# Will this change to a Trainium2 kernel pass its check?

The kernel runs 4 model parts in a row (falcon, t5enc, olmo, t5dec) on the 8 cores of one Trainium2 chip. It is written with Tile and Bass and kept as a source tree under src/, which a build step joins into one file. The check builds it, runs it in the instruction-level simulator with the race detector on, and compares the outputs with a reference. The source before the change passes.

## The change

~~~diff
--- a/src/common/columns.py
+++ b/src/common/columns.py
@@ -41,13 +41,6 @@
     scale = k.put("scale", [P, sums.shape[-1]], F32)
     norms.inverse_root(k, scale[:], sums[:], 1.0 / D, eps, slice(0, P))
     return scale
-def full_scale(k, x, bank, eps):
-    n = x.shape[-1]
-    sq = k.put("squared", [P, KT, n], BF)
-    k.act.activation(out=sq[:], in_=x, func=ACT.Square)
-    out = k.arena.bank(bank, [P, n], F32)
-    accumulate(k, out[:], [(k.consts.ones[:], sq[:, kt, :]) for kt in range(KT)])
-    return root(k, out, eps)
 def scaled(k, out, x, scale, parts=((0, 3), (3, 6), (11, 16), (6, 11))):
     for lo, hi in parts:
         engine = k.pool if hi == KT else k.dve
--- a/src/common/exchange.py
+++ b/src/common/exchange.py
@@ -1,12 +1,16 @@
 from contextlib import contextmanager
-from src.common.dims import BF, CORES, GROUP, KT, OWN, P, SHARE
+from src.common.dims import BF, CORES, GROUP, KT, OWN, P, PAIR, SHARE
+REPEAT = dict(repeat="R p f -> S p R f")
+STACK = dict(repeat="R p f -> S (R p) f")
 class Gathered:
-    def __init__(self, tile):
-        self.tile = tile
+    def __init__(self, tile, blocks=PAIR):
+        self.tile, self.count, self.part = tile, blocks, (tile[:], REPEAT)
+    def _view(self):
+        return self.tile[:].rearrange("p r (k j t) -> p r k j t", k=KT, t=SHARE)
     def moving(self, kt):
-        return self.tile[:].rearrange("p r (k j t) -> p r k j t", k=KT, t=SHARE)[:, :, kt].rearrange("p r j t -> p j r t")
+        return self._view()[:, :, kt].rearrange("p r j t -> p j r t")
     def blocks(self, j):
-        return self.tile[:].rearrange("p r (k j t) -> p r k j t", k=KT, t=SHARE)[:, :, :, j].rearrange("p r k t -> p k r t")
+        return self._view()[:, :, :, j].rearrange("p r k t -> p k r t")
 def travel(k, lane, moves, pattern):
     counted = not k.stage.startswith("d_")
     with k.tc.collective(replica_groups=GROUP, shared_outs=[dst for dst, _ in moves], sems=len(moves) + counted, stream=lane) as cc:
@@ -29,8 +33,6 @@
 OWNERS = dict(rearrange="R (S t) f -> S (R t) f", sizes={"t": SHARE})
 def scatter_rows(k, dst, src):
     travel(k, lane(k), [(dst, src)], OWNERS)
-REPEAT = dict(repeat="R p f -> S p R f")
-STACK = dict(repeat="R p f -> S (R p) f")
 @contextmanager
 def joint(k, parts, key="rows", apart=False):
     counted, n = not k.stage.startswith("d_"), len(parts)
--- a/src/common/plan.py
+++ b/src/common/plan.py
@@ -16,7 +16,7 @@
         offset += int(size * KB)
     return out
 def heads(when, size, offset):
-    return {name: at((offset + i * size * KB, size, when)) for i, name in enumerate(("qt", "kt", "v"))}
+    return {name: at((offset + int(i * size * KB), size, when)) for i, name in enumerate(("qt", "kt", "v"))}
 SPOTS = {
     "ident": always(CONST, 256),
     "sel": always(CONST + 256, 128),
--- a/src/common/publish.py
+++ b/src/common/publish.py
@@ -48,14 +48,17 @@
                     dst = out[block * P : (block + 1) * P, n * WIDE : (n + 1) * WIDE].rearrange("(r t) c -> r t c", t=SHARE)
                     k.sp.dma_start(out=dst, in_=every[:, i, at : at + SHARE, :])
     on_first(k, store)
-def activations(k, x, out, blocks):
+def activations(k, y, out, blocks):
     flips = k.ring(k.banks[-2:])
     for b in blocks:
-        row = k.put(f"orow{b}", [P, D], BF)
+        row, natural = k.put(f"orow{b}", [P, D], BF), k.put("nat", [P, KT, P], BF, skip=b * KT * P * 2)
+        for half in range(2):
+            tiles = slice(half * 8, half * 8 + 8)
+            k.copy(natural[:, tiles].rearrange("p k (r t) -> p k r t", r=CORES), y.blocks(b)[:, tiles])
         for half in range(2):
             flat = flips.next([P, KT // 2, P], BF)
             for i in range(KT // 2):
-                k.pe.transpose(out=flat[:, i, :], in_=x[:, half * 8 + i, b * P : (b + 1) * P], identity=k.consts.ident[:])
+                k.pe.transpose(out=flat[:, i, :], in_=natural[:, half * 8 + i, :], identity=k.consts.ident[:])
             k.copy(row[:, half * (D // 2) : (half + 1) * (D // 2)].rearrange("p (k c) -> p k c", c=P), flat[:])
         on_first(k, lambda: k.sp.dma_start(out=out[b * P : (b + 1) * P, :], in_=row[:]))
         yield busy(1.1)
--- a/src/olmo/layer.py
+++ b/src/olmo/layer.py
@@ -4,7 +4,7 @@
 from src.common.parts import OLMO
 from src.common.plan import HIGH
 from src.olmo import attn, mlp, qkv
-def main(k, x, before, vecs, late, later, memory):
+def main(k, x, before, vecs, late, later, memory, gain_next):
     k = k.at("o_in", HIGH, "main")
     xt = yield from as_is(k, x[OLMO.first], OLMO.first)
     k.quiet.remove("t5enc")
@@ -15,6 +15,6 @@
     x1t = yield from attn.steps(k.at("o_attn", HIGH), xt, heads, vecs["g_a2"])
     yield join(before.up)
     yield fork(Side(publish.rows(k, x, OLMO, k.outs[1], "y1_main"), True))
-    y = yield from mlp.steps(k.at("o_mlp", HIGH), x1t, vecs["g_m2"], before, late, later, memory)
+    y = yield from mlp.steps(k.at("o_mlp", HIGH), x1t, vecs["g_m2"], before, late, later, memory, gain_next)
     return y
 
--- a/src/olmo/mlp.py
+++ b/src/olmo/mlp.py
@@ -1,21 +1,24 @@
-from src.common import norms
-from src.common.chains import fork, until
-from src.common.dims import ACT, ALU, BF, CORES, KT, P
+from concourse import bass
+from src.common import flip, norms
+from src.common.chains import busy, fork, idle, until
+from src.common.dims import ACT, ALU, BF, CORES, D, F32, KT, OWN, P, SHARE, WIDE
+from src.common.exchange import Gathered, joint
 from src.common.glu import Glu
 from src.common.partial import keep_in
 from src.common.parts import OLMO
+from src.common.proj import accumulate
 from src.common.stream import Runs
 from src.olmo import config as c
-def steps(k, x1, gain, before, late, later, memory):
+def steps(k, x1, gain, before, late, later, memory, gain_next):
     total = before.x1
     weights = *(Runs(k.stream, f"olmo.{name}", c.RUN) for name in ("w_gate", "w_up")), None
-    normed = norms.Normed(k, total, OLMO, norms.rms_norm, c.EPS, gain, natural=True)
-    mlp = Glu(k, ACT.Silu, c.TILES, lambda q: x1, OLMO, "hid", keep_in(k, total), weights, normed.chains.get)
+    mlp = Glu(k, ACT.Silu, c.TILES, lambda q: x1, OLMO, "hid", keep_in(k, total), weights)
     used = lambda m: m % 2 and k.stream.done(f"olmo.w_gate{m // 2}", f"olmo.w_up{m // 2}")
     for i, step in enumerate(mlp.up(used)):
         yield step
         if i == 1:
             late(k)
+            own = own_tokens(k, x1)
     norms.warm(k)
     memory.start()
     yield fork(memory.chain)
@@ -24,14 +27,36 @@
     k.quiet.append("olmo")
     yield from mlp.down()
     k.stream.done("olmo.w_down")
-    yield until(normed.done(OLMO.first))
-    k.quiet.remove("olmo")
-    return added(k, x1.all(), normed.tiles[OLMO.first])
-def added(k, x1t, ht):
-    y = k.at("d_in").put("xt", [P, KT, c.TOKENS], BF)
-    natural = lambda t, b: t[:, :, b * P : (b + 1) * P].rearrange("p k (r t) -> p k r t", r=CORES)
-    for b in range(c.BLOCKS):
-        for engine, tiles in ((k.dve, slice(0, 12)), (k.pool, slice(12, KT))):
-            engine.tensor_tensor(out=natural(y, b)[:, tiles], in0=natural(x1t, b)[:, tiles], in1=ht.blocks(b)[:, tiles], op=ALU.add)
-    return y
+    there, q = k.at("d_in"), OLMO.first
+    h, y = Gathered(there.put("h", [P, CORES, KT * SHARE], BF), 1), Gathered(there.put("xt", [P, CORES, KT * OWN], BF))
+    with joint(k, [h.part, y.part]) as send:
+        k.quiet.remove("olmo")
+        yield until(mlp.rows.done)
+        xn = k.put("xn", [P, WIDE], BF, skip=q * WIDE * 2)
+        norms.rms_norm(k, total[q], xn, q, c.EPS)
+        yield idle(norms.NORM, True)
+        rows = flip.pair_to_channels(k, xn, q, gain, natural=True)
+        k.dve.tensor_tensor(out=rows[:], in0=rows[:], in1=own[:], op=ALU.add)
+        yield from send_normed(k, rows, gain_next, lambda src: send(0, src))
+        send(1, rows[:].rearrange("p k i -> p (k i)"))
+    yield idle(norms.GATHER - 1.0)
+    return h, y
+def own_tokens(k, x1):
+    own = k.put("last", [P, KT, OWN], BF)
+    view = x1.tile[:].rearrange("p r (m j s) -> p (r m) j s", m=2, s=P)
+    for j in range(c.BLOCKS):
+        k.act.dma_start(out=own[:, :, j * SHARE : (j + 1) * SHARE], in_=view[:, :, j, bass.ds(k.shared["me"] * SHARE, SHARE)], allow_slow_non_contiguous=True)
+    return own
+def send_normed(k, rows, gain, send):
+    x = rows[:, :, 0:SHARE]
+    sq, h, part = k.put("last", [P, KT, SHARE], BF, skip=1024), k.put("last", [P, KT, SHARE], BF, skip=1536), k.put("last", [P, KT, SHARE], F32, skip=2048)
+    k.act.activation(out=sq[:], in_=x, func=ACT.Square)
+    k.dve.tensor_tensor(out=part[:], in0=x, in1=gain[:].unsqueeze(2).to_broadcast([P, KT, SHARE]), op=ALU.mult)
+    yield idle(1.0, True)
+    sums, scale = k.arena.bank(k.banks[2], [P, SHARE], F32), k.put("stat", [P, SHARE], F32, skip=1344)
+    accumulate(k, sums[:], [(k.consts.ones[:], sq[:, kt, :]) for kt in range(KT)])
+    norms.inverse_root(k, scale[:], sums[:], 1.0 / D, c.EPS, slice(0, P))
+    k.dve.tensor_tensor(out=h[:], in0=part[:], in1=scale[:].unsqueeze(1).to_broadcast([P, KT, SHARE]), op=ALU.mult)
+    yield busy(0.5, True)
+    send(h[:].rearrange("p k t -> p (k t)"))
 
--- a/src/olmo/plan.py
+++ b/src/olmo/plan.py
@@ -20,7 +20,7 @@
     "x1own": at((QKV, 1, "o_out o_out")),
     "gate": at((WORK + 36 * KB, 4, "o_mlp o_mlp")),
     "hid": at((QKV, 4, "o_mlp o_mlp")),
-    "ht": at((HT + 8 * KB, 8, "o_mlp o_mlp")),
+    "last": at((QKV + 9 * KB, 3, "o_mlp o_mlp")),
 }
 ATTENTION = AttentionBanks((4, 5), (6,), 7, ())
 
--- a/src/schedule.py
+++ b/src/schedule.py
@@ -62,6 +62,6 @@
     normed, y, tail = yield from falcon.main(k, state, soon, in_qkv, in_falcon, entry)
     y, tail = yield from t5enc.main(k, normed, y, tail, flat, vecs["enc"], in_t5enc)
     kept = memory.Memory(k.at("d_in", LOW))
-    y = yield from olmo.main(k, y, tail, vecs["olmo"], in_olmo, in_decoder, kept)
-    yield from t5dec.main(k, y, vecs["dec"], kept.chain, lambda here, loads: send(here, "t5dec", loads))
+    h, y = yield from olmo.main(k, y, tail, vecs["olmo"], in_olmo, in_decoder, kept, vecs["dec"]["g_a"])
+    yield from t5dec.main(k, h, y, vecs["dec"], kept.chain, lambda here, loads: send(here, "t5dec", loads))
 
--- a/src/t5dec/attn.py
+++ b/src/t5dec/attn.py
@@ -1,24 +1,32 @@
+from concourse import bass
 from src.common import columns
 from src.common.attention import Attention
 from src.common.chains import busy, idle
-from src.common.dims import ALU, BF, F32, HEADS_DIM, KT, P
+from src.common.dims import ALU, BF, CORES, F32, HEADS_DIM, KT, P
 from src.common.exchange import joint
 from src.common.plan import HIGH
 from src.t5dec import config as c
 N = c.TOKENS
-def heads_of(k, name, h, spot, scale):
+def own_tiles(k, spot, y):
+    own = k.put(spot, [P, 2, N], BF)
+    view = y.blocks(0)[:, bass.ds(k.shared["me"] * 2, 2)]
+    for m in range(2):
+        k.act.dma_start(out=own[:, m, :].rearrange("p (r t) -> p r t", r=CORES), in_=view[:, m], allow_slow_non_contiguous=True)
+    return own
+def heads_of(k, name, moving, spot, scale):
     out, banks = k.put(spot, [P, 2, N], BF), k.ring()
     for m in range(2):
         psum = banks.next([P, N], F32)
-        cost = columns.project(k, k.stream.use("t5dec." + name), lambda kt: h[:, kt, :], psum[:], m)
+        cost = columns.project(k, k.stream.use("t5dec." + name), moving, psum[:], m)
         k.dve.tensor_scalar(out=out[:, m, :], in0=psum[:], scalar1=scale, scalar2=None, op0=ALU.mult)
         yield busy(cost)
     return out
-def values(k, h):
-    v, w, out = k.put("v", [P, 1, HEADS_DIM], BF), k.stream.use("t5dec.w_v"), k.ring(HIGH[2:]).next([P, HEADS_DIM], F32)
-    for kt in range(KT):
-        k.pe.matmul(out[:], lhsT=h[:, kt, :], rhs=w.part(kt, 0, HEADS_DIM), start=kt == 0, stop=kt == KT - 1)
-    k.copy(v[:, 0, :], out[:])
+def values(k, moving):
+    vt = yield from heads_of(k, "w_v", moving, "vt", 1.0)
+    v, flat = k.put("v", [P, 1, HEADS_DIM], BF), k.arena.bank(HIGH[3], [P, 2, P], BF)
+    for m in range(2):
+        k.pe.transpose(out=flat[:, m, :], in_=vt[:, m, :], identity=k.consts.ident[:])
+    k.copy(v[:, 0, :].rearrange("p (m t) -> p m t", m=2), flat[:])
     return v
 def attend(k, name, banks, q, keys, v, key_blocks, band, x, x1, gain, late=None):
     mixt, own = k.put("mixt", [P, 2, N], BF), k.put("own", [P, 2, N], BF)
--- a/src/t5dec/layer.py
+++ b/src/t5dec/layer.py
@@ -6,27 +6,19 @@
 from src.t5dec import attn, plan
 from src.t5dec import config as c
 N = c.TOKENS
-def main(k, y, vecs, memories, loads):
-    k = k.at("d_in", HIGH, "main")
-    x = y[:, :, 0:N]
-    x_own = columns.own_tiles(k, "own2", x)
-    h, gains = k.put("h", [P, KT, N], BF), vecs["g_a"][:].unsqueeze(2).to_broadcast([P, KT, N])
-    k.dve.tensor_tensor(out=h[:], in0=x, in1=gains, op=ALU.mult)
-    scale = columns.full_scale(k, x, HIGH[3], c.EPS)
-    yield busy(1.1)
-    columns.scaled(k, h, h, scale)
-    k = k.at("d_self", HIGH)
-    q = yield from attn.heads_of(k, "w_q", h, "qt", c.SCALE)
-    keys = yield from attn.heads_of(k, "w_k", h, "kt", 1.0)
-    v = attn.values(k, h)
-    yield busy(2.1)
+def main(k, h, y, vecs, memories, loads):
+    k = k.at("d_self", HIGH, "main")
+    x_own = attn.own_tiles(k, "own2", y)
+    q = yield from attn.heads_of(k, "w_q", h.moving, "qt", c.SCALE)
+    keys = yield from attn.heads_of(k, "w_k", h.moving, "kt", 1.0)
+    v = yield from attn.values(k, h.moving)
     k.stream.done("t5dec.w_q", "t5dec.w_k", "t5dec.w_v")
     x1 = k.put("own2", [P, 2, N], F32, skip=512)
     h = yield from attn.attend(k, "w_o", plan.ONE_BLOCK, q, keys, v, 1, lambda h, qb: k.consts.causal[:, P:], x_own, x1, vecs["g_c"])
     k.shared["y2"] = Side(publish.activations(k.at("d_cross", LOW), y, k.outs[2], range(2)))
     k.stream.done("t5dec.w_o")
     k = k.at("d_cross", HIGH)
-    q = yield from attn.heads_of(k, "w_cq", h, "qt", c.SCALE)
+    q = yield from attn.heads_of(k, "w_cq", lambda kt: h[:, kt, :], "qt", c.SCALE)
     k.stream.done("t5dec.w_cq")
     yield join(memories)
     loads(k, c.cross_loads(k.ins))
--- a/src/t5dec/plan.py
+++ b/src/t5dec/plan.py
@@ -9,7 +9,9 @@
     "mrow4": at((QKV + 12 * KB, 4, "d_in d_self")),
     "memt": at((WORK + 36 * KB, 4, "d_in d_self")),
     "mkey": at((WORK + 40 * KB, 1, "d_in d_self")),
-    **heads("d_self d_cross", 1, QKV + 9 * KB),
+    **heads("d_self d_cross", 0.5, QKV + 9 * KB),
+    "vt": at((QKV + 10 * KB + 512, 0.5, "d_self d_self")),
+    "nat": at((HT + 8 * KB, 8, "d_cross d_cross")),
     **{name: low + high for (name, low), high in zip(attention("d_self d_self", HT + 8 * KB, 128).items(), attention("d_cross d_cross").values())},
     "xt": at((HT + 24 * KB, 8, "d_in d_mlp")),
     "h": at((WORK + 24 * KB, 4, "d_in d_mlp")),
~~~

## Review

The diff moves the final OLMO norm, residual add and the T5 decoder's first norm into a per-core computation followed by a joint exchange. Where does the common plan in src/common/plan.py place its constants, regions and shared tiles such as "xn" and "stat", and how does at() express lifetimes?

~~~text
$ cat -n src/common/plan.py | sed -n '1,55p'
1	KB = 1024
2	STAGES = (
3	    "start f_in f_qkv f_attn f_out f_mlp e_in e_qkv e_attn e_out e_mlp "
4	    "o_in o_qkv o_attn o_out o_mlp d_in d_self d_cross d_mlp"
5	).split()
6	CONST, ROWS, CROSS, HT, QKV, WORK, Y, STREAM, TOP = (n * KB for n in (0, 6, 26, 34, 66, 82, 123, 147, 207))
7	def at(*places):
8	    return [(offset, int(size * KB), *when.split()) for offset, size, when in places]
9	def always(offset, size):
10	    return [(offset, size, "start", "d_mlp")]
11	def attention(when, offset=WORK, keys=1024):
12	    sizes = {"s": keys // 128, "p": keys / 256, "pt": keys / 256, "mix": 1, "qpad": 2, "mixt": max(keys / 256, 0.5)}
13	    out = {}
14	    for name, size in sizes.items():
15	        out[name] = at((offset, size, when))
16	        offset += int(size * KB)
17	    return out
18	def heads(when, size, offset):
19	    return {name: at((offset + i * size * KB, size, when)) for i, name in enumerate(("qt", "kt", "v"))}
20	SPOTS = {
21	    "ident": always(CONST, 256),
22	    "sel": always(CONST + 256, 128),
23	    "norm": always(CONST + 384, 512),
24	    "pick": always(CONST + 2304, 128),
25	    "ones": always(CONST + 2432, 256),
26	    "causal": always(CONST + 2688, 512),
27	    "eps": always(CONST + 3200, 32),
28	    "vecs": always(CONST + 3232, 992),
29	    "onesf": always(CONST + 4224, 512),
30	    "stat": always(CONST + 4736, 1408),
31	    "x": at((ROWS, 8, "start d_mlp")),
32	    "xn": at((ROWS + 8 * KB, 4, "start o_mlp")),
33	    "hown": at((ROWS + 12 * KB, 4, "start o_mlp")),
34	    "yrow": at((ROWS + 16 * KB, 4, "start d_mlp")),
35	    "ysend": at((Y + 16 * KB, 8, "start d_mlp")),
36	    "ysend2": at((CROSS, 8, "start e_out")),
37	    "yrecv": at((Y, 16, "f_attn d_mlp")),
38	    "stream": always(STREAM, TOP - STREAM),
39	}
40	def merged(*tables):
41	    spots = {}
42	    for table in tables:
43	        for name, places in table.items():
44	            spots.setdefault(name, []).extend(places)
45	    order = {s: i for i, s in enumerate(STAGES)}
46	    live = [(name, o, o + n, order[a], order[b]) for name, places in spots.items() for o, n, a, b in places]
47	    for i, (name, lo, hi, a, b) in enumerate(live):
48	        assert lo % 32 == 0 and hi <= TOP and a <= b, name
49	        for other, lo2, hi2, a2, b2 in live[:i]:
50	            assert hi <= lo2 or hi2 <= lo or b < a2 or b2 < a, f"{name} and {other} share bytes"
51	    return spots
52	LOW, HIGH = (0, 1, 2, 3), (4, 5, 6, 7)
53	class AttentionBanks:
54	    def __init__(self, scores, probs, mix, proj):
55	        self.scores, self.probs, self.mix, self.proj = scores, probs, mix, proj
~~~

In src/common/exchange.py the diff moves REPEAT and STACK and gives Gathered a part. Who increments and who waits in travel and joint, and what does joint do on entry and at send?

~~~text
$ cat -n src/common/exchange.py | sed -n '1,47p'
1	from contextlib import contextmanager
2	from src.common.dims import BF, CORES, GROUP, KT, OWN, P, SHARE
3	class Gathered:
4	    def __init__(self, tile):
5	        self.tile = tile
6	    def moving(self, kt):
7	        return self.tile[:].rearrange("p r (k j t) -> p r k j t", k=KT, t=SHARE)[:, :, kt].rearrange("p r j t -> p j r t")
8	    def blocks(self, j):
9	        return self.tile[:].rearrange("p r (k j t) -> p r k j t", k=KT, t=SHARE)[:, :, :, j].rearrange("p r k t -> p k r t")
10	def travel(k, lane, moves, pattern):
11	    counted = not k.stage.startswith("d_")
12	    with k.tc.collective(replica_groups=GROUP, shared_outs=[dst for dst, _ in moves], sems=len(moves) + counted, stream=lane) as cc:
13	        left = dict(local_sem=cc.sems[-1]) if counted else {}
14	        incs = [cc.remote_dma_broadcast_einops(dst, src, remote_sem=sem, **pattern, **left) for sem, (dst, src) in zip(cc.sems, moves)]
15	        if counted:
16	            cc.wait_inc(cc.sems[-1], len(moves) * k.pool.remote_dma_broadcast_local_sem_inc, acquire_for_writing=[src for _, src in moves])
17	        for sem, inc, (dst, _) in zip(cc.sems, incs, moves):
18	            cc.wait_inc(sem, inc, acquire=[dst])
19	LANES = 4
20	def lane(k):
21	    k.lanes[0] += 1
22	    return k.channel, k.lanes[0] % LANES
23	def gather_pair(k, spot, skip, hown):
24	    tile = k.put(spot, [P, CORES, KT * OWN], BF, skip)
25	    travel(k, lane(k), [(tile[:], hown[:].rearrange("p k i -> p (k i)"))], REPEAT)
26	    return Gathered(tile)
27	def gather_small(k, dst, src):
28	    travel(k, k.channel, [(dst[:], src)], REPEAT)
29	OWNERS = dict(rearrange="R (S t) f -> S (R t) f", sizes={"t": SHARE})
30	def scatter_rows(k, dst, src):
31	    travel(k, lane(k), [(dst, src)], OWNERS)
32	REPEAT = dict(repeat="R p f -> S p R f")
33	STACK = dict(repeat="R p f -> S (R p) f")
34	@contextmanager
35	def joint(k, parts, key="rows", apart=False):
36	    counted, n = not k.stage.startswith("d_"), len(parts)
37	    k.lanes[0] += 1
38	    k.quiet.append(key)
39	    with k.tc.collective(replica_groups=GROUP, shared_outs=[dst for dst, _ in parts], sems=(1 + counted) * n, stream=(k.channel, key, k.lanes[0] % LANES)) as cc:
40	        def send(j, src):
41	            left = dict(local_sem=cc.sems[n + j]) if counted else {}
42	            inc = cc.remote_dma_broadcast_einops(parts[j][0], src, remote_sem=cc.sems[j], **parts[j][1], **left)
43	            if counted:
44	                cc.wait_inc(cc.sems[n + j], k.pool.remote_dma_broadcast_local_sem_inc, acquire_for_writing=[src], block_collective=apart and j < n - 1)
45	            cc.wait_inc(cc.sems[j], inc, acquire=[parts[j][0]])
46	        yield send
47	    k.quiet.remove(key)
~~~

plan.py lines 45-50 assert that placements with overlapping stages share no bytes; travel and joint drop the local send wait for stages starting with "d_". Which tiles does the decoder place in HT, QKV and WORK, and in which stages?

~~~text
$ cat -n src/t5dec/plan.py | sed -n '1,35p'
1	from src.common.plan import CROSS, HT, KB, QKV, ROWS, WORK, Y, AttentionBanks, at, attention, heads
2	SPOTS = {
3	    "kc": at((CROSS, 4, "d_in d_mlp")),
4	    "vc": at((CROSS + 4 * KB, 4, "d_in d_mlp")),
5	    "wkv": at((WORK + 8 * KB, 16, "d_in d_self")),
6	    "mrow": at((WORK, 8, "d_in d_self")),
7	    "mrow2": at((WORK + 28 * KB, 8, "d_in d_self")),
8	    "mrow3": at((HT + 16 * KB, 8, "d_in d_self")),
9	    "mrow4": at((QKV + 12 * KB, 4, "d_in d_self")),
10	    "memt": at((WORK + 36 * KB, 4, "d_in d_self")),
11	    "mkey": at((WORK + 40 * KB, 1, "d_in d_self")),
12	    **heads("d_self d_cross", 1, QKV + 9 * KB),
13	    **{name: low + high for (name, low), high in zip(attention("d_self d_self", HT + 8 * KB, 128).items(), attention("d_cross d_cross").values())},
14	    "xt": at((HT + 24 * KB, 8, "d_in d_mlp")),
15	    "h": at((WORK + 24 * KB, 4, "d_in d_mlp")),
16	    "mixf": at((HT, 4, "d_self d_cross")),
17	    "yf": at((HT + 4 * KB, 4, "d_self d_mlp")),
18	    "squared": at((ROWS + 8 * KB, 4, "d_in d_mlp")),
19	    "squares": at((ROWS + 12 * KB, 1, "d_in d_mlp")),
20	    "scale": at((ROWS + 13 * KB, 0.5, "d_in d_mlp")),
21	    "own": at((ROWS + 13 * KB + 512, 1, "d_in d_mlp")),
22	    "own2": at((ROWS + 14 * KB + 512, 1.5, "d_in d_mlp")),
23	    "orow": at((HT + 8 * KB, 4, "d_mlp d_mlp")),
24	    "orow0": at((HT + 16 * KB, 4, "d_cross d_cross")),
25	    "orow1": at((HT + 20 * KB, 4, "d_cross d_cross")),
26	    "gate": at((WORK + 36 * KB, 4, "d_mlp d_mlp")),
27	    "hid": at((QKV, 4, "d_mlp d_mlp")),
28	    "hidf": at((WORK, 12, "d_mlp d_mlp")),
29	    "wco": at((WORK + 28 * KB, 8, "d_cross d_cross")),
30	    "down0": at((WORK + 12 * KB, 8, "d_mlp d_mlp")),
31	    "down1": at((WORK + 28 * KB, 8, "d_mlp d_mlp")),
32	    "down2": at((HT + 12 * KB, 4, "d_mlp d_mlp")),
33	}
34	ONE_BLOCK = AttentionBanks((4, 5), (6,), 7, ())
35	MEMORY = AttentionBanks((4, 0), (6, 2), 7, ())
~~~

What does src/schedule.py run around the OLMO layer and the decoder, and in which order?

~~~text
$ cat -n src/schedule.py | sed -n '1,66p'
1	from concourse import mybir
2	from src.common.chains import Driver, Wire
3	from src.common.consts import Consts
4	from src.common.kernel import Kernel
5	from src.common import norms, plan
6	from src.common.inputs import Vectors
7	from src.common.plan import LOW
8	from src.falcon import config as falcon_config
9	from src.falcon import enter as falcon_enter
10	from src.falcon import layer as falcon
11	from src.falcon import plan as falcon_plan
12	from src.olmo import config as olmo_config
13	from src.olmo import layer as olmo
14	from src.olmo import plan as olmo_plan
15	from src.t5dec import config as t5dec_config
16	from src.t5dec import layer as t5dec
17	from src.t5dec import memory
18	from src.t5dec import plan as t5dec_plan
19	from src.t5enc import bias
20	from src.t5enc import config as t5enc_config
21	from src.t5enc import layer as t5enc
22	from src.t5enc import plan as t5enc_plan
23	ORDERED = {mybir.EngineType.PE, mybir.EngineType.Activation, mybir.EngineType.DVE, mybir.EngineType.Pool}
24	def run(tc, ins, outs):
25	    spots = plan.merged(plan.SPOTS, falcon_plan.SPOTS, t5enc_plan.SPOTS, olmo_plan.SPOTS, t5dec_plan.SPOTS)
26	    with tc.sbuf_pool(name="arena", bufs=1) as sbuf, tc.psum_pool(name="banks", bufs=1) as psum, tc.manual_schedule(engines=ORDERED):
27	        driver = Driver()
28	        driver.run(program(Kernel(tc, ins, outs, sbuf, psum, spots, Wire(driver))))
29	def program(k):
30	    ins = k.ins
31	    send = lambda here, prefix, loads, after=None: k.stream.send(here, [(f"{prefix}.{key}", *rest) for key, *rest in loads], after)
32	    norms.warm(k)
33	    k.shared["me"] = k.act.partition_id()
34	    k.consts, k.vectors = Consts(k), Vectors(k)
35	    k.sends += [(spot, i * 4096) for i in range(2) for spot in ("ysend", "ysend2")]
36	    k.receives = k.at("f_attn").slots("yrecv", 8192, 2)
37	    k.free += k.receives.places
38	    state = falcon_enter.State(k.at("f_in"))
39	    first_loads = list(falcon_config.loads(ins))
40	    send(k, "falcon", first_loads[:3])
41	    flat = bias.skewed(k)
42	    vecs = {}
43	    def soon():
44	        load = k.vectors.load
45	        vecs.update(enc=load("t5enc", "g_a g_m"), olmo=load("olmo", "g_a2") | load("olmo", "g_m2", True), dec=load("t5dec", "g_a g_c g_m", True))
46	        k.vectors.start(k.pool)
47	        bias.skew(k, flat)
48	    def in_qkv():
49	        after = k.shared["last section"]
50	        send(k, "falcon", first_loads[3:], after)
51	    def in_falcon(here):
52	        after = k.shared["last section"]
53	        send(here, "falcon", falcon_config.late_loads(ins), after)
54	        send(here, "t5enc", t5enc_config.loads(ins), after)
55	    def in_t5enc(here):
56	        send(here, "olmo", olmo_config.loads(ins), k.shared["last section"])
57	    def in_olmo(here):
58	        send(here, "olmo", olmo_config.late_loads(ins), k.shared["last section"])
59	    def in_decoder(here):
60	        send(here.at("d_in"), "t5dec", t5dec_config.loads(ins))
61	    entry = lambda here, rows: t5enc.entry(here, rows, vecs["enc"])
62	    normed, y, tail = yield from falcon.main(k, state, soon, in_qkv, in_falcon, entry)
63	    y, tail = yield from t5enc.main(k, normed, y, tail, flat, vecs["enc"], in_t5enc)
64	    kept = memory.Memory(k.at("d_in", LOW))
65	    y = yield from olmo.main(k, y, tail, vecs["olmo"], in_olmo, in_decoder, kept)
66	    yield from t5dec.main(k, y, vecs["dec"], kept.chain, lambda here, loads: send(here, "t5dec", loads))
~~~

The new code relies on idle, busy, until, fork and join; how does src/common/chains.py advance several chains?

~~~text
$ cat -n src/common/chains.py | sed -n '1,57p'
1	def busy(us, small=False):
2	    return "busy", us, small
3	def idle(us, small=False):
4	    return "idle", us, small
5	def until(test):
6	    return "until", test, False
7	def fork(side):
8	    return "fork", side, False
9	def join(side):
10	    return "join", side, False
11	class Side:
12	    def __init__(self, steps, small=False):
13	        self.steps, self.small = steps, small
14	        self.ready, self.done, self.test, self.urgent = 0.0, False, always, False
15	def always():
16	    return True
17	class Wire:
18	    def __init__(self, driver):
19	        self.driver, self.free = driver, 0.0
20	    def send(self, us):
21	        self.free = max(self.free, self.driver.now) + us
22	        return self.free - self.driver.now
23	class Driver:
24	    def __init__(self):
25	        self.now, self.chains, self.lost = 0.0, [], 0.0
26	    def run(self, steps):
27	        self.chains.append(Side(steps))
28	        while live := [c for c in self.chains if not c.done]:
29	            live = [c for c in live if c.test()]
30	            ready = [c for c in live if c.ready <= self.now]
31	            if ready:
32	                self._advance(min(ready, key=lambda c: (not c.small, not c.urgent)))
33	            else:
34	                soonest = min(c.ready for c in live)
35	                self.lost, self.now = self.lost + soonest - self.now, soonest
36	    def _advance(self, chain):
37	        chain.test = always
38	        try:
39	            what, value, small = next(chain.steps)
40	        except StopIteration:
41	            chain.done = True
42	            return
43	        if what in ("busy", "idle"):
44	            chain.small = small
45	        if what == "busy":
46	            self.now += value
47	        elif what == "idle":
48	            chain.ready = self.now + value
49	        elif what == "until":
50	            chain.test = value
51	        elif what == "fork":
52	            value.ready = self.now
53	            self.chains.append(value)
54	        else:
55	            chain.test, value.urgent = (lambda: value.done), True
56	            if value not in self.chains:
57	                self.chains.append(value)
~~~

The rewritten decoder head replaces the first part of main in src/t5dec/layer.py; which stages, joins and banks followed the old head, and who else reads y later in the layer?

~~~text
$ cat -n src/t5dec/layer.py | sed -n '1,50p'
1	from src.common import columns, norms, publish
2	from src.common.chains import Side, busy, fork, join
3	from src.common.dims import ACT, ALU, BF, F32, KT, P
4	from src.common.glu import WideGlu
5	from src.common.plan import HIGH, LOW
6	from src.t5dec import attn, plan
7	from src.t5dec import config as c
8	N = c.TOKENS
9	def main(k, y, vecs, memories, loads):
10	    k = k.at("d_in", HIGH, "main")
11	    x = y[:, :, 0:N]
12	    x_own = columns.own_tiles(k, "own2", x)
13	    h, gains = k.put("h", [P, KT, N], BF), vecs["g_a"][:].unsqueeze(2).to_broadcast([P, KT, N])
14	    k.dve.tensor_tensor(out=h[:], in0=x, in1=gains, op=ALU.mult)
15	    scale = columns.full_scale(k, x, HIGH[3], c.EPS)
16	    yield busy(1.1)
17	    columns.scaled(k, h, h, scale)
18	    k = k.at("d_self", HIGH)
19	    q = yield from attn.heads_of(k, "w_q", h, "qt", c.SCALE)
20	    keys = yield from attn.heads_of(k, "w_k", h, "kt", 1.0)
21	    v = attn.values(k, h)
22	    yield busy(2.1)
23	    k.stream.done("t5dec.w_q", "t5dec.w_k", "t5dec.w_v")
24	    x1 = k.put("own2", [P, 2, N], F32, skip=512)
25	    h = yield from attn.attend(k, "w_o", plan.ONE_BLOCK, q, keys, v, 1, lambda h, qb: k.consts.causal[:, P:], x_own, x1, vecs["g_c"])
26	    k.shared["y2"] = Side(publish.activations(k.at("d_cross", LOW), y, k.outs[2], range(2)))
27	    k.stream.done("t5dec.w_o")
28	    k = k.at("d_cross", HIGH)
29	    q = yield from attn.heads_of(k, "w_cq", h, "qt", c.SCALE)
30	    k.stream.done("t5dec.w_cq")
31	    yield join(memories)
32	    loads(k, c.cross_loads(k.ins))
33	    yield fork(k.shared["y2"])
34	    behind = lambda: loads(k.at("d_mlp"), c.late_loads(k.ins, (0, 2)))
35	    h = yield from attn.attend(k, "w_co", plan.MEMORY, q, k.shared["kc"], k.shared["vc"], c.MEMORY // P, None, x1, x1, vecs["g_m"], behind)
36	    norms.warm_gelu(k)
37	    k.stream.done("t5dec.w_co")
38	    loads(k.at("d_mlp"), c.late_loads(k.ins, (1,)))
39	    k = k.at("d_mlp", HIGH)
40	    use = k.stream.use
41	    w_down = lambda i, r, j: use(f"t5dec.w_down{i}").tiles[0][:, r, j, :]
42	    places = [("hidf", 0), ("hidf", 4096), ("hidf", 8192)]
43	    mlp = WideGlu(k, ACT.Gelu_apprx_tanh, c.TILES, h, use("t5dec.w_gate"), use("t5dec.w_up"), w_down, places)
44	    yield from mlp.up()
45	    outs = [k.arena.bank(bank, [P, N], F32) for bank in HIGH[:2]]
46	    yield from mlp.down([out[:] for out in outs], slice(0, N))
47	    own = k.put("own", [P, 2, N], BF)
48	    for m in range(2):
49	        k.dve.tensor_tensor(out=own[:, m, :], in0=outs[m][:], in1=x1[:, m, :], op=ALU.add)
50	    publish.own_columns(k, own, k.outs[3])
~~~

layer.py line 35 hands "behind" of line 34 to attend; it loads d_mlp weights after the fork of y2; "nat" (HT+8 KB, 8 KB, d_cross) overlaps "down2" at HT+12 KB in d_mlp. When does attend call late, against the yields of the y2 side?

~~~text
$ cat -n src/t5dec/attn.py | sed -n '1,45p'
1	from src.common import columns
2	from src.common.attention import Attention
3	from src.common.chains import busy, idle
4	from src.common.dims import ALU, BF, F32, HEADS_DIM, KT, P
5	from src.common.exchange import joint
6	from src.common.plan import HIGH
7	from src.t5dec import config as c
8	N = c.TOKENS
9	def heads_of(k, name, h, spot, scale):
10	    out, banks = k.put(spot, [P, 2, N], BF), k.ring()
11	    for m in range(2):
12	        psum = banks.next([P, N], F32)
13	        cost = columns.project(k, k.stream.use("t5dec." + name), lambda kt: h[:, kt, :], psum[:], m)
14	        k.dve.tensor_scalar(out=out[:, m, :], in0=psum[:], scalar1=scale, scalar2=None, op0=ALU.mult)
15	        yield busy(cost)
16	    return out
17	def values(k, h):
18	    v, w, out = k.put("v", [P, 1, HEADS_DIM], BF), k.stream.use("t5dec.w_v"), k.ring(HIGH[2:]).next([P, HEADS_DIM], F32)
19	    for kt in range(KT):
20	        k.pe.matmul(out[:], lhsT=h[:, kt, :], rhs=w.part(kt, 0, HEADS_DIM), start=kt == 0, stop=kt == KT - 1)
21	    k.copy(v[:, 0, :], out[:])
22	    return v
23	def attend(k, name, banks, q, keys, v, key_blocks, band, x, x1, gain, late=None):
24	    mixt, own = k.put("mixt", [P, 2, N], BF), k.put("own", [P, 2, N], BF)
25	    heads = Attention(k, banks, c.HEAD, lambda qb: q[:], [(keys, key_blocks * P)], lambda j: v[:, j, :], lambda qb: key_blocks, band, 1.0, lambda qb, flat: k.copy(mixt[:], flat), key_blocks * P)
26	    mixed, every, full = columns.Wide(k, "mixf", N), columns.Squares(k, N), columns.Wide(k, "yf", N)
27	    with joint(k, [mixed.part, full.part, every.part], "columns") as send:
28	        yield from heads.steps((0,))
29	        send(0, columns.flat(mixt[:]))
30	        if late:
31	            late()
32	        yield idle(columns.HALF)
33	        for m in range(2):
34	            out = k.arena.bank(HIGH[m], [P, N], F32)
35	            cost = columns.project(k, k.stream.use("t5dec." + name), mixed.moving, out[:], m)
36	            k.dve.tensor_tensor(out=x1[:, m, :], in0=out[:], in1=x[:, m, :], op=ALU.add)
37	            k.dve.tensor_scalar(out=own[:, m, :], in0=x1[:, m, :], scalar1=gain[:, m : m + 1], scalar2=None, op0=ALU.mult)
38	            yield busy(cost)
39	        send(1, columns.flat(own[:]))
40	        send(2, columns.own_squares(k, x1[:], HIGH[3]))
41	    yield idle(columns.HALF, True)
42	    scale = columns.spread_scale(k, every, HIGH[2], c.EPS)
43	    h = k.put("h", [P, KT, N], BF)
44	    columns.scaled(k, h, full.all(), scale)
45	    return h
~~~

Which tiles do late_loads(ins, (0, 2)) and late_loads(ins, (1,)) name in src/t5dec/config.py?

~~~text
$ cat -n src/t5dec/config.py | sed -n '1,28p'
1	from src.common.dims import CORES, HEADS_DIM
2	from src.common.shards import spec
3	from src.common.stream import by_row
4	TOKENS, HEAD, HIDDEN, MEMORY, MODEL = 128, 64, 5120, 1024, 2048
5	HEADS = HEADS_DIM // HEAD
6	OWN_HIDDEN = HIDDEN // CORES
7	TILES = OWN_HIDDEN // 128
8	EPS = 1e-6
9	SCALE = 0.125
10	SHARDS = spec("t5dec", columns="w_q w_k w_v w_o w_cq w_ck w_cv w_co w_gate w_up w_down", vector="g_c g_m")
11	def loads(ins):
12	    spot = "rewind"
13	    for name in ("w_q", "w_k", "w_v", "w_o", "w_cq"):
14	        yield name, by_row(ins["t5dec_" + name]), "tiles", spot
15	        spot = "stream"
16	def cross_loads(ins):
17	    yield "w_co", by_row(ins["t5dec_w_co"]), "tiles", "wco"
18	    yield "w_gate", by_row(ins["t5dec_w_gate"]), "tiles", "rewind"
19	    yield "w_up", by_row(ins["t5dec_w_up"]), "tiles", "stream"
20	def late_loads(ins, runs):
21	    down = list(down_loads(ins["t5dec_w_down"], TILES))
22	    for i in runs:
23	        key, source, cut, _ = down[i]
24	        yield key, source, cut, f"down{i}"
25	def down_loads(w, tiles):
26	    view = w[:, :].rearrange("(r j p) n -> p r j n", r=CORES, j=tiles)
27	    for i, lo in enumerate(range(0, tiles, 2)):
28	        yield f"w_down{i}", view[:, :, lo : min(lo + 2, tiles), :], "tiles", "stream"
~~~

How many yields does Attention in src/common/attention.py make, with what costs, before attend reaches the call to late?

~~~text
$ cat -n src/common/attention.py | sed -n '1,80p'
1	from src.common.chains import busy
2	from src.common.dims import ACT, ALU, BANK, BF, F32, HEADS_DIM, P
3	from src.common.norms import FREE
4	HUGE = 3.0e38
5	class Softmax:
6	    def __init__(self, k, most):
7	        self.k = k
8	        self.scores, self.probs = k.slots("s", 4 * most, 2), k.slots("p", 2 * most, 2)
9	        self.low, self.total = k.slots("stat", 32, 8, 256), k.slots("stat", 32, 4, 512)
10	    def sums(self, heads):
11	        return self.total.next([P, heads], F32)
12	    def shifted(self, scores, keys, band, scale):
13	        s, low = self.scores.next([P, keys], F32), self.low.next([P, 1], F32)
14	        self.k.dve.tensor_tensor_reduce(out=s[:], in0=scores[:, 0:keys], in1=band, scale=-scale, scalar=HUGE, op0=ALU.add, op1=ALU.min, accum_out=low[:])
15	        return s[:], low, -1.0
16	    def plain(self, scores, keys):
17	        low = self.low.next([P, 1], F32)
18	        self.k.dve.reduce_max(out=low[:], in_=scores[:, 0:keys], axis=FREE, negate=True)
19	        return scores[:, 0:keys], low, 1.0
20	    def exponentials(self, s, low, sign, total):
21	        p = self.probs.next([P, s.shape[-1]], BF)
22	        self.k.act.activation(out=p[:], in_=s, func=ACT.Exp, bias=low[:], scale=sign, accum_out=total)
23	        return p
24	class Attention:
25	    def __init__(self, k, banks, e, queries, keys, values, key_blocks, band, scale, done, most=1024):
26	        self.k, self.e, self.queries, self.keys, self.values, self.key_blocks, self.band, self.scale, self.done = k, e, queries, keys, values, key_blocks, band, scale, done
27	        self.soft, self.heads = Softmax(k, most), HEADS_DIM // e
28	        self.scores, self.flips, self.mix_bank = k.ring(banks.scores), k.ring(banks.probs), banks.mix
29	        self.pts, self.mixes, self.inverses = k.slots("pt", 2 * most, 2), k.slots("mix", 512, 2), k.slots("stat", 32, 4, 640)
30	        self.shifts, self.probs, self.ready, self.total, self.out, self.mixed = {}, {}, {}, {}, {}, []
31	        self.pads, self.padded = [], {}
32	        if e < P:
33	            self.pads = [k.put("qpad", [P, self.heads, P], BF, skip=i * 1024) for i in range(2)]
34	            for pad in self.pads:
35	                k.dve.memset(pad[:], 0.0)
36	    def _pad(self, qb):
37	        if not self.pads:
38	            return
39	        pad, per = self.pads[len(self.padded) % 2], P // self.e
40	        self.padded[qb] = pad
41	        for s in range(per):
42	            rows = slice(s * self.e, (s + 1) * self.e)
43	            out = pad[:].rearrange("p (m s) t -> p m s t", s=per)[rows, :, s, :]
44	            self.k.dve.tensor_copy(out, self.queries(qb)[rows])
45	    def steps(self, blocks):
46	        work = [(qb, h) for qb in blocks for h in range(self.heads)]
47	        self._pad(work[0][0])
48	        for i in range(len(work) + 3):
49	            if i < len(work):
50	                self._score(*work[i])
51	            if 0 < i <= len(work):
52	                self._weigh(*work[i - 1])
53	            while self.mixed:
54	                self._hand_on(self.mixed.pop())
55	            if 1 < i <= len(work) + 1:
56	                self._flip(*work[i - 2])
57	            if i > 2:
58	                self._mix(*work[i - 3])
59	            if i + 1 < len(work) and work[i + 1][1] == 0:
60	                self._pad(work[i + 1][0])
61	            yield busy(0.3 + 0.25 * self.key_blocks(work[min(i, len(work) - 1)][0]))
62	        self._hand_on(self.mixed.pop())
63	    def _score(self, qb, h):
64	        k, e, n = self.k, self.e, self.key_blocks(qb)
65	        m, keys = h * e // P, n * P
66	        s, lhsT = self.scores.next([P, keys], F32), self.padded[qb][:, h, :] if self.pads else self.queries(qb)[:, m, :]
67	        at = 0
68	        for tile, count in self.keys:
69	            for lo in range(0, min(count, keys - at), BANK):
70	                hi = min(lo + BANK, count, keys - at)
71	                k.pe.matmul(s[:, at + lo : at + hi], lhsT=lhsT, rhs=tile[:, m, lo:hi], start=True, stop=True)
72	            at += count
73	        if h == 0:
74	            self.total[qb] = self.soft.sums(self.heads)
75	        self.shifts[qb, h] = self.soft.shifted(s, keys, self.band(h, qb), self.scale) if self.band else self.soft.plain(s, keys)
76	    def _weigh(self, qb, h):
77	        self.probs[qb, h] = self.soft.exponentials(*self.shifts.pop((qb, h)), self.total[qb][:, h : h + 1])
78	    def _flip(self, qb, h):
79	        k, p, n = self.k, self.probs.pop((qb, h)), self.key_blocks(qb)
80	        flat, pt = self.flips.next([P, n, P], BF), self.pts.next([P, n, P], BF)
~~~

attention.py line 61 yields busy at every step and chains.py lines 28-46 leave a busy chain ready, so late() likely precedes the y2 side. Does _pump in stream.py put the tile of a spot such as "down2" at once, or hold it while something is live?

~~~text
$ cat -n src/common/stream.py | sed -n '77,123p'
77	    def _pump(self):
78	        stuck, waiting, self.waiting = False, self.waiting, []
79	        for unit in waiting:
80	            if unit.spot == "stream":
81	                stuck = stuck or any(unit.meets(u) for u in self.live)
82	            if stuck and unit.spot == "stream":
83	                self.waiting.append(unit)
84	            else:
85	                self._start(unit)
86	    def _start(self, unit):
87	        shape, source = list(unit.source.shape), unit.source
88	        tile = unit.k.put(unit.spot, shape, BF, unit.lo)
89	        if isinstance(source, Channels):
90	            moves = source.moves(tile)
91	        elif len(shape) == 4:
92	            moves = [(tile[:, :, j, :], source[:, :, j, :]) for j in range(shape[2])]
93	        elif source.ap[1][0] == shape[2] or shape[2] * size_of(BF) <= SHORT:
94	            moves = [(tile[:], source)]
95	        else:
96	            moves = [(tile[:, j, :], source[:, j, :]) for j in range(shape[1])]
97	        self.load(tile, moves, SHORT, unit.after)
98	        self.weights[unit.key].tiles.append(tile)
99	        self.missing[unit.key] -= 1
100	        self.live.append(unit)
101	    def load(self, tile, moves, most=SHORT, after=None):
102	        sem = self.sems[self.turn % SEMS]
103	        self.turn += 1
104	        burst(self.k, self.queue, sem, [tile], moves, most, after)
105	    def has(self, key):
106	        return self.missing.get(key) == 0
107	    def use(self, key):
108	        assert self.has(key), f"{key} is used before its bytes came free"
109	        return self.weights[key]
110	class Channels:
111	    def __init__(self, view, first, last):
112	        self.view, self.first, self.shape = view, first, [P, last - first, view.shape[3]]
113	    def __getitem__(self, at):
114	        if len(at) == 3:
115	            return Channels(self.view[:, :, :, at[2]], self.first, self.first + self.shape[1])
116	        return Channels(self.view, self.first + at[1].start, self.first + at[1].stop)
117	    def moves(self, tile):
118	        per = KT // QUADS
119	        return [(tile[:, i : i + per, :], self.view[:, (self.first + i) // per, :, :]) for i in range(0, self.shape[1], per)]
120	def by_channel(w):
121	    return Channels(w[:, :].rearrange("(n p b) c -> p n b c", n=QUADS, p=P), 0, KT)
122	def by_row(w):
123	    return w[:, :].rearrange("(k p) n -> p k n", p=P)
~~~

_start puts the tile at once for a spot other than "stream"; layer.py line 33 is the fork of y2 and plan.py line 32 "down2". What do the docs say of a tile placed over an older one by offset?

~~~text
$ grep -rnE 'offset=|overlap|released|release|last (use|access|read)|manual_schedule' docs
(library or docs, not printed)
~~~

The grep in docs/ pointed to docs/trainium-docs/programming-models/02-tile.md lines 29 and 48-56 on tiles with offsets. What does that page say of the first write over earlier overlapping tiles, and of their later readers?

~~~text
$ cat -n docs/trainium-docs/programming-models/02-tile.md | sed -n '44,100p'
(library or docs, not printed)
~~~

The page 02-tile.md line 48 showed, for SBUF and PSUM tiles placed with an offset, that the first write to one is held until earlier-written tiles on those bytes are used for the last time. SP is absent from ORDERED, so its order stays open. Does the y2 copy block behind "down2"?

## Verdict

1. The change gathers h and y through one joint, and publish.activations now copies blocks to "nat" first: HT+8 KB, block b at skip b*4096.
2. Before, that side read the natural y directly and wrote orow0 and orow1 (HT+16 and HT+20 KB), clear of the d_mlp tile "down2" (HT+12 KB, 4 KB; t5dec/plan.py 23-25, 32). Now nat of block 1 fills HT+12 to HT+16 KB, the bytes of "down2". The assertion (plan.py 50) passes because the stages differ.
3. Order: layer.py 33 forks y2, but main comes first among equals and stays ready through busy (chains.py 28-46). attend yields only busy until late() (attn.py 28-31), which puts "down2" at once (stream.py 80-88). The side starts at the following idle.
4. Block 1's copy must wait for the last use of "down2", in WideGlu.down's matmuls (layer.py 41-46). Those stand on PE behind block 1's transposes, which need the copy. PE, Activation and DVE keep written order (schedule.py 23): a cycle.
5. Closed: "last" ends at 3072 bytes, inside its spot; o_mlp is counted, so the sources are waited for (exchange.py 36-45).
6. Open: reuse of joint semaphores, other users of "stat" at 1344, and SP being unordered, which could let block 1 go first. The cycle weighs most.

Forecast: deadlock.

## The check

~~~text
tile_stack_falcon_t5_olmo_t5dec_b.py: 51 modules, 1960 lines
E   concourse.bass_interp.DeadlockException: Deadlock detected!
E   Tile down1_1229_10464 (needed by I-14091, InstRemoteWaitInc from src/common/stream.py:9) is waiting for a slot of tag 'offset=112640 bytes=8192 bufs=1 align_bytes=32' of pool 'arena' (bufs=1); all of that tag's slots are held by wco_1161_9890.
E   Tile nat_1206_10262 (needed by I-10263, InstTensorCopy from src/common/kernel.py:42) is waiting for a slot of tag 'offset=47104 bytes=4096 bufs=1 align_bytes=32' of pool 'arena' (bufs=1); all of that tag's slots are held by down2_1200_10215.
E   If the tiles on a line above must be live at the same time, raise bufs= for their tag or give some of them another tag.
E   If tiles on the same bytes must be live at the same time, give one of them other bytes, for example with offset= or a larger ring window.
Core 0 deadlocked waiting for tile slot down1_1229_10464 (space=SB, bytes=1048576, tag=Some("offset=112640 bytes=8192 bufs=1 align_bytes=32_arena_95")) in I-14091
Core 0 deadlocked waiting for tile slot nat_1206_10262 (space=SB, bytes=524288, tag=Some("offset=47104 bytes=4096 bufs=1 align_bytes=32_arena_95")) in I-10263
Core 0 deadlocked waiting for tile slot nat_1206_10262 (space=SB, bytes=524288, tag=Some("offset=47104 bytes=4096 bufs=1 align_bytes=32_arena_95")) in I-10264
(cores stuck: [0]; every core's waits and its program are in check.log)
1 failed
~~~

## Finding the cause

The message names nat_1206 at offset 47104 (46 KB, HT plus 12 KB), held by down2_1200, as layer.py line 34 and the plan suggested; the down1 line follows from it. Which tiles does t5enc/plan.py keep in HT or QKV while the tail runs beside the decoder?

~~~text
$ cat -n src/t5enc/plan.py | sed -n '1,14p'
1	from src.common.plan import HT, KB, QKV, WORK, AttentionBanks, at, attention, heads
2	SPOTS = {
3	    "early": at((WORK, 24, "f_mlp e_qkv")),
4	    **heads("e_qkv e_out", 4, QKV),
5	    "vt": at((QKV + 12 * KB, 4, "e_qkv e_qkv")),
6	    **attention("e_attn e_out"),
7	    "band": at((WORK + 24 * KB, 12, "e_qkv e_out")),
8	    "ht": at((HT, 8, "e_out o_qkv")),
9	    "ht2": at((HT + 8 * KB, 16, "e_out o_out")),
10	    "hid": at((QKV, 4, "e_mlp e_mlp")),
11	    "hid2": at((QKV + 4 * KB, 5, "e_mlp d_mlp")),
12	    "gate": at((WORK + 36 * KB, 4, "e_mlp o_out")),
13	}
14	ATTENTION = AttentionBanks((0, 2), (4, 5), 6, (7,))
~~~

The second block needs bytes other than those of "down2", and the tail's "hid2" holds QKV plus 4 to 9 KB until d_mlp: which placements in src/ name QKV or HT?

~~~text
$ grep -rnE 'QKV|HT \+|\(HT|"orow|"nat"' src
src/common/publish.py:54:        row, natural = k.put(f"orow{b}", [P, D], BF), k.put("nat", [P, KT, P], BF, skip=b * KT * P * 2)
src/common/publish.py:70:    row = k.put("orow", [P, CORES, HEADS_DIM], BF)
src/common/plan.py:6:CONST, ROWS, CROSS, HT, QKV, WORK, Y, STREAM, TOP = (n * KB for n in (0, 6, 26, 34, 66, 82, 123, 147, 207))
src/t5dec/plan.py:1:from src.common.plan import CROSS, HT, KB, QKV, ROWS, WORK, Y, AttentionBanks, at, attention, heads
src/t5dec/plan.py:8:    "mrow3": at((HT + 16 * KB, 8, "d_in d_self")),
src/t5dec/plan.py:9:    "mrow4": at((QKV + 12 * KB, 4, "d_in d_self")),
src/t5dec/plan.py:12:    **heads("d_self d_cross", 0.5, QKV + 9 * KB),
src/t5dec/plan.py:13:    "vt": at((QKV + 10 * KB + 512, 0.5, "d_self d_self")),
src/t5dec/plan.py:14:    "nat": at((HT + 8 * KB, 8, "d_cross d_cross")),
src/t5dec/plan.py:15:    **{name: low + high for (name, low), high in zip(attention("d_self d_self", HT + 8 * KB, 128).items(), attention("d_cross d_cross").values())},
src/t5dec/plan.py:16:    "xt": at((HT + 24 * KB, 8, "d_in d_mlp")),
src/t5dec/plan.py:18:    "mixf": at((HT, 4, "d_self d_cross")),
src/t5dec/plan.py:19:    "yf": at((HT + 4 * KB, 4, "d_self d_mlp")),
src/t5dec/plan.py:25:    "orow": at((HT + 8 * KB, 4, "d_mlp d_mlp")),
src/t5dec/plan.py:26:    "orow0": at((HT + 16 * KB, 4, "d_cross d_cross")),
src/t5dec/plan.py:27:    "orow1": at((HT + 20 * KB, 4, "d_cross d_cross")),
src/t5dec/plan.py:29:    "hid": at((QKV, 4, "d_mlp d_mlp")),
src/t5dec/plan.py:34:    "down2": at((HT + 12 * KB, 4, "d_mlp d_mlp")),
src/olmo/plan.py:1:from src.common.plan import CROSS, HT, KB, QKV, WORK, AttentionBanks, at, attention, heads
src/olmo/plan.py:6:    **heads("o_qkv o_attn", 1, QKV + 9 * KB),
src/olmo/plan.py:9:    "spin": at((QKV + 12 * KB, 4, "o_qkv o_qkv")),
src/olmo/plan.py:10:    "junk": at((QKV, 1, "o_qkv o_qkv")),
src/olmo/plan.py:12:    "xt": at((HT + 24 * KB, 8, "o_in o_mlp")),
src/olmo/plan.py:14:    "x1t": at((HT, 8, "o_attn d_in")),
src/olmo/plan.py:15:    "squared": at((QKV + 9 * KB, 4, "o_out o_out")),
src/olmo/plan.py:16:    "squares": at((QKV + 13 * KB, 2, "o_attn o_out")),
src/olmo/plan.py:17:    "scale": at((QKV + 15 * KB, 1, "o_out o_out")),
src/olmo/plan.py:18:    "xown": at((QKV + KB, 1, "o_qkv o_out")),
src/olmo/plan.py:19:    "own": at((QKV + 2 * KB, 2, "o_out o_out")),
src/olmo/plan.py:20:    "x1own": at((QKV, 1, "o_out o_out")),
src/olmo/plan.py:22:    "hid": at((QKV, 4, "o_mlp o_mlp")),
src/olmo/plan.py:23:    "last": at((QKV + 9 * KB, 3, "o_mlp o_mlp")),
src/falcon/plan.py:1:from src.common.plan import HT, KB, QKV, WORK, AttentionBanks, at, attention, heads
src/falcon/plan.py:3:    "ht": at((HT, 24, "start e_attn")),
src/falcon/plan.py:4:    "ht2": at((HT + 24 * KB, 8, "start e_in")),
src/falcon/plan.py:5:    **heads("f_qkv f_out", 4, QKV),
src/falcon/plan.py:6:    "vt": at((QKV + 12 * KB, 4, "f_qkv f_out")),
src/falcon/plan.py:10:    "hid": at((QKV, 12, "f_mlp f_mlp")),
src/falcon/plan.py:11:    "hid2": at((QKV + 12 * KB, 4, "f_mlp e_in")),
src/t5enc/plan.py:1:from src.common.plan import HT, KB, QKV, WORK, AttentionBanks, at, attention, heads
(46 lines in all)
~~~

In src/t5enc/tail.py, line 21 waits for y2 before the second pair's down; with which stage and spots does the tail run, so that a new place for "nat" does not meet a tile the tail still holds?

~~~text
$ cat -n src/t5enc/tail.py | sed -n '1,22p'
1	from src.common import norms, publish
2	from src.common.chains import Side, always, fork
3	from src.common.parts import ENC_TAIL, Part
4	from src.common.plan import LOW
5	from src.t5enc import mlp
6	from src.t5enc import config as c
7	class Tail:
8	    def __init__(self, k, s):
9	        self.x1 = s.x1
10	        self.normed = norms.Normed(k.at("e_out", LOW, "tail"), s.x1, ENC_TAIL, norms.rms_norm, c.EPS, s.vecs["g_m"], None, "ht2")
11	        self.down = Side(down(k, s))
12	        self.up = Side(up(k, s, self.normed, self.down))
13	def up(k, s, normed, then):
14	    k = k.at("e_mlp", LOW, "tail")
15	    there = k.at("e_mlp", LOW, "publish")
16	    out = lambda q: Side(publish.rows(there, s.y, Part(q, q + 1), k.outs[1], f"y1_{q}"), True)
17	    s.tail_mlp = mlp.units(k, s, normed, "hid2", out)
18	    yield from s.tail_mlp.up(lambda m: k.stream.done(f"t5enc.w_gate{m}", f"t5enc.w_up{m}"))
19	    yield fork(then)
20	def down(k, s):
21	    yield from s.tail_mlp.down(lambda q: always if q == ENC_TAIL.first else lambda: "y2" in k.shared and k.shared["y2"].done)
22	    k.stream.done("t5enc.w_down")
~~~

The changed publish.activations puts orow and nat per block; which lines need the new spot name, and which other functions there put "orow"?

~~~text
$ cat -n src/common/publish.py | sed -n '1,72p'
1	from concourse import mybir
2	from concourse.libnrt import ArmIdentity
3	from concourse.replica_groups import get_cc_xor_peer_info
4	from src.common.chains import busy, idle, until
5	from src.common.dims import BF, CORES, D, GROUP, HEADS_DIM, KT, OWN, P, QUADS, SHARE, WIDE
6	from src.common.parts import PAIRS
7	ARMS = 128
8	ENGINES = 2
9	def route(arm):
10	    rank = arm.logical % CORES
11	    peer = get_cc_xor_peer_info(arm.logical, rank, node_id_4=arm.node_id_4)
12	    return rank, peer, peer.peer_dma_mask
13	def engine_masks():
14	    common = [0xFFFF] * CORES
15	    for i in range(ARMS):
16	        rank, _, mask = route(ArmIdentity(i, n=ARMS))
17	        common[rank] &= mask
18	    masks = []
19	    for rank, mask in enumerate(common):
20	        bits = [i for i in range(16) if mask >> i & 1]
21	        masks.append(sum(1 << bits[(ENGINES * rank + j) % len(bits)] for j in range(ENGINES)))
22	    return masks
23	def send(k, dst, moves, last=False):
24	    masks, total = engine_masks(), ENGINES * len(moves)
25	    with k.tc.collective(replica_groups=GROUP, shared_outs=[dst], sems=2, stream="first", alternate_barrier_sems=True) as cc:
26	        for arm in k.tc.SwitchCoreId([mybir.EngineType.Pool], n=ARMS):
27	            rank, peer, _ = route(arm)
28	            for src, place in moves:
29	                cc.remote_dma(place(rank), src, remote_sem=cc.sems[0], local_sem=cc.sems[1], pid=peer.peer_pid, routing_id=peer.peer_routing_id, dma_engine_mask=masks[rank])
30	            cc.wait_inc(cc.sems[1], total, acquire_for_writing=[src for src, _ in moves], block_collective=last)
31	            if rank == 0:
32	                cc.wait_inc(cc.sems[0], CORES * total, acquire=[dst])
33	def on_first(k, emit):
34	    for arm in k.tc.SwitchCoreId([k.sp.engine], n=ARMS):
35	        if arm.logical % CORES == 0:
36	            emit()
37	def rows(k, ys, part, out, name):
38	    every = k.nc.dram_tensor(name, [CORES, len(part.pairs), P, WIDE], BF)
39	    yield until(lambda: not k.quiet)
40	    place = lambda i: lambda rank: every[rank, i]
41	    send(k, every[:, :, :, :], [(ys[q][:], place(i)) for i, q in enumerate(part.pairs)])
42	    yield idle(30.0, True)
43	    def store():
44	        for i, q in enumerate(part.pairs):
45	            for j, block in enumerate(PAIRS[q]):
46	                for n in range(QUADS):
47	                    at = n * OWN + j * SHARE
48	                    dst = out[block * P : (block + 1) * P, n * WIDE : (n + 1) * WIDE].rearrange("(r t) c -> r t c", t=SHARE)
49	                    k.sp.dma_start(out=dst, in_=every[:, i, at : at + SHARE, :])
50	    on_first(k, store)
51	def activations(k, y, out, blocks):
52	    flips = k.ring(k.banks[-2:])
53	    for b in blocks:
54	        row, natural = k.put(f"orow{b}", [P, D], BF), k.put("nat", [P, KT, P], BF, skip=b * KT * P * 2)
55	        for half in range(2):
56	            tiles = slice(half * 8, half * 8 + 8)
57	            k.copy(natural[:, tiles].rearrange("p k (r t) -> p k r t", r=CORES), y.blocks(b)[:, tiles])
58	        for half in range(2):
59	            flat = flips.next([P, KT // 2, P], BF)
60	            for i in range(KT // 2):
61	                k.pe.transpose(out=flat[:, i, :], in_=natural[:, half * 8 + i, :], identity=k.consts.ident[:])
62	            k.copy(row[:, half * (D // 2) : (half + 1) * (D // 2)].rearrange("p (k c) -> p k c", c=P), flat[:])
63	        on_first(k, lambda: k.sp.dma_start(out=out[b * P : (b + 1) * P, :], in_=row[:]))
64	        yield busy(1.1)
65	def own_columns(k, own, out):
66	    flat, mine = k.arena.bank(k.banks[2], [P, 2, P], BF), k.put("own", [P, HEADS_DIM], BF, skip=512)
67	    for m in range(2):
68	        k.pe.transpose(out=flat[:, m, :], in_=own[:, m, :], identity=k.consts.ident[:])
69	    k.dve.tensor_copy(mine[:].rearrange("p (m c) -> p m c", m=2), flat[:])
70	    row = k.put("orow", [P, CORES, HEADS_DIM], BF)
71	    send(k, row[:, :, :], [(mine[:], lambda rank: row[:, rank, :])], last=True)
72	    on_first(k, lambda: k.sp.dma_start(out=out[:, :].rearrange("t (r c) -> t r c", r=CORES), in_=row[:]))
~~~

publish.py lines 54, 57 and 61 put, write and read "nat", and only line 54 names the spot; t5enc's "hid2" stays at QKV plus 4 to 9 KB until d_mlp, and QKV plus 12 to 16 KB has no listed d_cross or d_mlp tile. For the forecast: who else uses "stat", at which offsets?

~~~text
$ grep -rnE '"stat"' src
src/common/plan.py:30:    "stat": always(CONST + 4736, 1408),
src/common/attention.py:9:        self.low, self.total = k.slots("stat", 32, 8, 256), k.slots("stat", 32, 4, 512)
src/common/attention.py:29:        self.pts, self.mixes, self.inverses = k.slots("pt", 2 * most, 2), k.slots("mix", 512, 2), k.slots("stat", 32, 4, 640)
src/olmo/mlp.py:56:    sums, scale = k.arena.bank(k.banks[2], [P, SHARE], F32), k.put("stat", [P, SHARE], F32, skip=1344)
src/olmo/qkv.py:16:    raw, part = k.put("rope", [P, c.BLOCKS, 2, HEADS_DIM], F32, skip=2048), k.put("stat", [P, N], F32, skip=1152)
src/olmo/qkv.py:30:            every = k.put("stat", [P, CORES, N], F32, skip=1184)
src/olmo/qkv.py:47:    both = k.put("stat", [P, 2, N], F32, skip=1184 + 4 * CORES * N)
src/falcon/attn.py:10:    slopes = k.put("stat", [P, c.HEADS], BF, skip=1024)
src/falcon/attn.py:14:    gap, wide = k.put("band", [P, c.HEADS, WIDTH], F32), k.put("stat", [P, c.HEADS], F32, skip=1056)
~~~

Does pipeline.py emit the evacuation inside run, so that the total which rms_norm reads is written before the chain's own next step, or can it be held back?

~~~text
$ cat -n src/common/pipeline.py | sed -n '1,31p'
1	class Evacuation:
2	    def __init__(self, engine, emit, tiles, behind=None):
3	        self.engine, self.emit, self.tiles, self.behind = engine, emit, tiles, behind
4	def chain(out, pairs):
5	    return [(out, lhsT, rhs, i == 0, i == len(pairs) - 1) for i, (lhsT, rhs) in enumerate(pairs)]
6	def side_by_side(outs, terms):
7	    return [(out, *term(n), i == 0, i == len(terms) - 1) for i, term in enumerate(terms) for n, out in enumerate(outs)]
8	class Group:
9	    def __init__(self, bank, matmuls, reads, evacuation):
10	        self.bank, self.matmuls, self.reads, self.evacuation = bank, matmuls, reads, evacuation
11	class Pipeline:
12	    def __init__(self, k):
13	        self.sems = {name: k.tc.alloc_semaphore(f"pipeline_{name}") for name in ("pe", "act", "dve")}
14	    def run(self, k, groups):
15	        done, count = {}, dict.fromkeys(self.sems, 0)
16	        def mark(engine, inst, used):
17	            inst.then_inc(self.sems[engine], 1)
18	            count[engine] += 1
19	            done[self.sems[engine], count[engine]] = list({id(t): t for t in used}.values())
20	        with k.tc.tile_critical(sync_engine=k.pe.engine, done=done) as section:
21	            for group in groups:
22	                for out, lhsT, rhs, start, stop in group.matmuls:
23	                    inst = k.pe.matmul(out, lhsT=lhsT, rhs=rhs, start=start, stop=stop)
24	                mark("pe", inst, group.reads)
25	                evacuation = group.evacuation
26	                engine = k.act if evacuation.engine == "act" else k.dve
27	                engine.wait_ge(self.sems["pe"], count["pe"])
28	                if evacuation.behind and count[evacuation.behind]:
29	                    engine.wait_ge(self.sems[evacuation.behind], count[evacuation.behind])
30	                mark(evacuation.engine, evacuation.emit(), [group.bank, *evacuation.tiles])
31	        k.shared["last section"] = section
~~~

In check.log, do the scheduler's lines name any stuck instruction or tile slot besides nat_1206 and down1_1229, which would point to a second cause?

~~~text
$ grep -rnE 'waiting for a slot|held by|Deadlock detected|waiting for tile slot' check.log
3683:Core 0 deadlocked waiting for tile slot down1_1229_10464 (space=SB, bytes=1048576, tag=Some("offset=112640 bytes=8192 bufs=1 align_bytes=32_arena_95")) in instruction I-14091
3684:Core 0 deadlocked waiting for tile slot nat_1206_10262 (space=SB, bytes=524288, tag=Some("offset=47104 bytes=4096 bufs=1 align_bytes=32_arena_95")) in instruction I-10263
3685:Core 0 deadlocked waiting for tile slot nat_1206_10262 (space=SB, bytes=524288, tag=Some("offset=47104 bytes=4096 bufs=1 align_bytes=32_arena_95")) in instruction I-10264
11138:E   concourse.bass_interp.DeadlockException: Deadlock detected!
11139:E   Tile down1_1229_10464 (needed by I-14091, InstRemoteWaitInc from src/common/stream.py:9) is waiting for a slot of tag 'offset=112640 bytes=8192 bufs=1 align_bytes=32' of pool 'arena' (bufs=1); all of that tag's slots are held by wco_1161_9890.
11140:E   Tile nat_1206_10262 (needed by I-10263, InstTensorCopy from src/common/kernel.py:42) is waiting for a slot of tag 'offset=47104 bytes=4096 bufs=1 align_bytes=32' of pool 'arena' (bufs=1); all of that tag's slots are held by down2_1200_10215.
~~~

check.log lines 3683-3685 name no slot beyond nat_1206 and down1_1229; pipeline.py lines 20-30 emit each evacuation inside run, and the "stat" list shows scale at 1344 clear of the attention slots. Does moving block 1 of "nat" to QKV plus 12 KB, where "mrow4" ends in d_self, free the build?

The message names nat_1206 at offset 47104, which is HT (34 KB) plus 12 KB: the slot is held by down2_1200. The change's line 14 of src/t5dec/plan.py gives "nat" 8 KB from HT+8 KB, and publish.py line 54 puts block 1 at skip 4096, on the bytes of "down2" (line 34). attend calls late(), which puts and loads "down2" at once, before its idle lets the y2 side start. The copy into nat of block 1 then waits for the last use of "down2" in WideGlu.down, whose matmuls follow block 1's transposes in the written PE order. Those transposes need the copy, so neither can start. The down1 line, held by wco_1161, follows likely from the same blocked engines.

~~~diff
--- a/src/common/publish.py
+++ b/src/common/publish.py
@@ -51,7 +51,7 @@
 def activations(k, y, out, blocks):
     flips = k.ring(k.banks[-2:])
     for b in blocks:
-        row, natural = k.put(f"orow{b}", [P, D], BF), k.put("nat", [P, KT, P], BF, skip=b * KT * P * 2)
+        row, natural = k.put(f"orow{b}", [P, D], BF), k.put(f"nat{b}", [P, KT, P], BF)
         for half in range(2):
             tiles = slice(half * 8, half * 8 + 8)
             k.copy(natural[:, tiles].rearrange("p k (r t) -> p k r t", r=CORES), y.blocks(b)[:, tiles])
--- a/src/t5dec/plan.py
+++ b/src/t5dec/plan.py
@@ -11,7 +11,8 @@
     "mkey": at((WORK + 40 * KB, 1, "d_in d_self")),
     **heads("d_self d_cross", 0.5, QKV + 9 * KB),
     "vt": at((QKV + 10 * KB + 512, 0.5, "d_self d_self")),
-    "nat": at((HT + 8 * KB, 8, "d_cross d_cross")),
+    "nat0": at((HT + 8 * KB, 4, "d_cross d_cross")),
+    "nat1": at((QKV + 12 * KB, 4, "d_cross d_cross")),
     **{name: low + high for (name, low), high in zip(attention("d_self d_self", HT + 8 * KB, 128).items(), attention("d_cross d_cross").values())},
     "xt": at((HT + 24 * KB, 8, "d_in d_mlp")),
     "h": at((WORK + 24 * KB, 4, "d_in d_mlp")),
~~~

The build likely no longer stops, since block 1 now lies on the bytes of "mrow4", whose readers end before the join of the memory chain, and the check likely passes. What remains unseen is the run itself: the reuse of joint semaphores and the race detector's view of the new exchange.

~~~text
tile_stack_falcon_t5_olmo_t5dec_b.py: 51 modules, 1961 lines
Relative error of output 0 in the simulator: 5.224e-03
Relative error of output 1 in the simulator: 6.656e-03
Relative error of output 2 in the simulator: 7.688e-03
Relative error of output 3 in the simulator: 8.652e-03
1 passed
~~~

The fix was run again with one part left out at a time (lines of the changed kernel):
- src/common/publish.py:54: needed; without it: E   KeyError: 'nat'
- src/t5dec/plan.py:14: needed; without it: E   KeyError: 'nat0'

## Why

In src/common/publish.py the change put block 1 of "nat" at skip 4096, so at HT+12 KB, the bytes of "down2" in src/t5dec/plan.py. In src/t5dec/attn.py, late() puts "down2" before the idle that lets the y2 side start. Block 1's copy then waited for "down2", whose use in mlp.down (src/t5dec/layer.py) is written behind block 1's transposes, and these need the copy. The scheduler stopped the build, naming nat_1206 held by down2_1200; with only block 1 moved, to QKV+12 KB, the check passed. The runs isolate the shared bytes; the order that closes the cycle is read from the code.

In these runs the build stopped when the y2 side wrote a tile on the bytes of "down2", and held when its tiles lay clear of them.

Read before the verdict: src/common/plan.py:1-55, src/common/exchange.py:1-47, src/t5dec/plan.py:1-35, src/schedule.py:1-66, src/common/chains.py:1-57, src/t5dec/layer.py:1-50, src/t5dec/attn.py:1-45, src/t5dec/config.py:1-28, src/common/attention.py:1-80, src/common/stream.py:77-123, docs/trainium-docs/programming-models/02-tile.md:44-100.
